# Will this change to a Trainium2 kernel pass its check?

The kernel runs 3 model parts in a row (opt, t5dec, granited) on the 8 cores of one Trainium2 chip. It is written with Tile and Bass and kept as a source tree under src/, which a build step joins into one file. The check builds it, runs it in the instruction-level simulator with the race detector on, and compares the outputs with a reference. The source before the change passes.

## The change

~~~diff
--- a/src/common/kit.py
+++ b/src/common/kit.py
@@ -17,14 +17,16 @@
     def tile(self, shape, dtype, tag):
         return self.arena.tile(shape, dtype, tag)
     def after(self, later, earlier):
+        if earlier is None:
+            return
         how = mybir.DependencyInfo(mybir.DependencyClass.Sync, mybir.DependencyReason.DATA)
         self.tc.add_manual_dep(later.ins, earlier.ins.name, how, reason="queue policy")
     def phase(self, ins):
         if self.pending:
             self.pending.pop(0)(ins)
-    def flush(self, ins):
+    def flush(self):
         while self.pending:
-            self.pending.pop(0)(ins)
+            self.pending.pop(0)(None)
     def claim(self, tag, count=1):
         if self.left[tag] < count:
             yield Until(lambda: self.left[tag] >= count)
--- a/src/granited/plan.py
+++ b/src/granited/plan.py
@@ -1,10 +1,10 @@
 from src.common.layout import plain_rows, weight_rows
 from src.common.names import P
 from src.common.stream import Load, empty, fine, whole
-from src.granited.config import BATCH, HEAD, LAYERS
-def loads(ins):
+from src.granited.config import BATCH, HEAD
+def loads(ins, layers):
     out = []
-    for layer in range(LAYERS):
+    for layer in layers:
         key = lambda *name: ("granite", layer, *name)
         w = lambda name: ins[f"granited_w_{name}"][layer]
         past = lambda n: ins[f"granited_{n}_past"][layer].rearrange("b o (p h) e -> p (b o) (h e)", h=2)
--- a/src/granited/stages.py
+++ b/src/granited/stages.py
@@ -33,8 +33,7 @@
     for half in range(2):
         turn = kit.arena.turn([BATCH, SEG, P])
         for g in range(SEG):
-            ins = kit.transpose(turn[:, g, :], every[:, half * SEG + g, :])
+            kit.transpose(turn[:, g, :], every[:, half * SEG + g, :])
         kit.copy(view[:, half], turn[:])
     kit.nc.sync.dma_start(out=out, in_=rows[:])
-    kit.flush(ins)
 
--- a/src/schedule.py
+++ b/src/schedule.py
@@ -20,7 +20,8 @@
 def loads(ins):
     out = opt_plan.attention_loads(ins, 0) + t5_plan.memory_loads(ins) + opt_plan.mlp_loads(ins, 0)
     out += opt_plan.attention_loads(ins, 1) + opt_plan.mlp_loads(ins, 1)
-    return out + t5_plan.loads(ins) + t5_plan.mlp_loads(ins) + granite_plan.loads(ins)
+    out += t5_plan.loads(ins) + t5_plan.mlp_loads(ins, "t5") + granite_plan.loads(ins, [0, 1])
+    return out + t5_plan.mlp_loads(ins, "t5 all") + granite_plan.loads(ins, [2])
 def later(act, when):
     yield Wait(when)
     act()
@@ -53,11 +54,12 @@
         weave.add(memory.prepare(kit, second.memory, stream), 2.5)
         weave.add(t5.take(kit, second, given), -2)
         weave.add(run_ahead(kit, second, stream, given), -2)
-        weave.add(t5.decoder(kit, second, stream, given, outs[1]), -3)
+        weave.add(t5.decoder(kit, second, stream, given, outs[1]), -1)
         for i in range(GRANITE_LAYERS):
             weave.add(turn_keys(kit, stream, i, third), 20 + i)
         weave.add(more_slots(stream, given), -4)
         weave.add(granite.decode(kit, third, stream, given, outs[2]), -2)
         weave.run()
+        kit.flush()
     print(f"weave: {weave.now:.0f} us, PE idle {weave.idle:.0f}:", *weave.marks)
 
--- a/src/t5dec/attention.py
+++ b/src/t5dec/attention.py
@@ -28,7 +28,7 @@
     yield Wait(0.8)
     turned = yield from turn_columns(kit, rows[:], 4, "rows")
     yield Wait(0.8)
-    mixed = yield from attend(kit, -3, turned[:, 0:2, :], turned[:, 2:4, :], lambda b: values[:], P, 0)
+    mixed = yield from attend(kit, -1, turned[:, 0:2, :], turned[:, 2:4, :], lambda b: values[:], P, 0)
     return (yield from _output(kit, stream, "o", mixed))
 def cross_attention(kit, stream, every, memory):
     yield from stream.need(("t5", "cq"), ("t5", "co"))
@@ -43,6 +43,6 @@
     yield Wait(0.7)
     turned = yield from turn_columns(kit, rows[:], 2, "q")
     yield Wait(0.6)
-    mixed = yield from attend(kit, -3, turned[:], memory.keys[:], lambda b: memory.values[:, b, :], MEMORY)
+    mixed = yield from attend(kit, -1, turned[:], memory.keys[:], lambda b: memory.values[:, b, :], MEMORY)
     return (yield from _output(kit, stream, "co", mixed))
 
--- a/src/t5dec/mlp.py
+++ b/src/t5dec/mlp.py
@@ -3,16 +3,17 @@
 from src.common.names import BF16, P
 from src.common.weave import Wait
 from src.t5dec.config import DOWN_LOADS, GATE_LOADS, HIDDEN
+WHO = "t5 all"
 PIECES = ((0, 320), (320, 640))
 def _weights(stream, name):
-    tiles = [stream.get("t5", name, i) for i in range(len(GATE_LOADS))]
+    tiles = [stream.get(WHO, name, i) for i in range(len(GATE_LOADS))]
     def of(j, cols):
         h, g = j // 8, j % 8
         i = next(i for i, (a, b) in enumerate(GATE_LOADS) if a <= g < b)
         return tiles[i][:, g - GATE_LOADS[i][0], h, cols]
     return of
 def mlp(kit, stream, every):
-    yield from stream.need(*(("t5", n, i) for n in ("gate", "up", "down") for i in range(3)))
+    yield from stream.need(*((WHO, n, i) for n in ("gate", "up", "down") for i in range(3)))
     gate, up = _weights(stream, "gate"), _weights(stream, "up")
     yield from kit.claim("hid")
     hid = kit.tile([P, HIDDEN], BF16, "hid")
@@ -25,18 +26,18 @@
         kit.release("acc", 2)
     for i in range(len(GATE_LOADS)):
         for n in ("gate", "up"):
-            stream.done("t5", n, i)
+            stream.done(WHO, n, i)
     yield Wait(4.5)
     yield from kit.claim("hidT")
     turned = yield from turn_columns(kit, hid[:], HIDDEN // P, "hidT")
     yield Wait(0.7)
     down = []
     for i, (a, b) in enumerate(DOWN_LOADS):
-        tile = stream.get("t5", "down", i)
+        tile = stream.get(WHO, "down", i)
         down += [tile[:, k, :] for k in range(b - a)]
     part = yield from partial_rows(kit, lambda k: turned[:, k, :], down)
     for i in range(len(DOWN_LOADS)):
-        stream.done("t5", "down", i)
+        stream.done(WHO, "down", i)
     kit.release("hid")
     kit.release("hidT")
     return part
--- a/src/t5dec/plan.py
+++ b/src/t5dec/plan.py
@@ -13,13 +13,13 @@
     out.append(fine(("t5", "cq"), weight_rows(w("cq")), 2))
     out.append(fine(("t5", "co"), plain_rows(w("co")), 2))
     return out
-def mlp_loads(ins):
+def mlp_loads(ins, who):
     w = lambda name: ins[f"t5dec_w_{name}"]
     out = []
     for i, (a, b) in enumerate(GATE_LOADS):
         for n in ("gate", "up"):
-            out.append(fine(("t5", n, i), weight_rows(w(n))[:, a:b], 2))
+            out.append(fine((who, n, i), weight_rows(w(n))[:, a:b]))
     for i, (a, b) in enumerate(DOWN_LOADS):
-        out.append(fine(("t5", "down", i), plain_rows(w("down"))[:, a:b], 2))
+        out.append(fine((who, "down", i), plain_rows(w("down"))[:, a:b]))
     return out
 
~~~

## Review

The diff changes after and flush in src/common/kit.py, so that flush passes None to each pending callable and after returns early on None. This read is to show the whole class: what fills pending, and how claim and release count.

~~~text
$ cat -n src/common/kit.py | sed -n '1,75p'
1	from concourse import mybir
2	from src.common.arena import ACC, ATT, PLAN, Arena
3	from src.common.consts import Consts
4	from src.common.names import ACT
5	from src.common.weave import Until, Weave
6	class Kit:
7	    def __init__(self, tc, stack):
8	        self.tc, self.nc = tc, tc.nc
9	        self.weave = Weave()
10	        self.nc.scalar.preload_act_table_set("natural_log_exp_and_others")
11	        self.arena = Arena(tc, stack)
12	        self.const = Consts(self.nc, self.arena.const)
13	        self.exchange = self.stream = None
14	        self.pending = []
15	        self.busy = {"act": 0.0, "dve": 0.0}
16	        self.left = {"acc": ACC[1], "att": ATT[1]} | {tag: PLAN[tag][2] for tag in ("hid", "hidT", "prob", "prob_small", "turn", "turn_small")}
17	    def tile(self, shape, dtype, tag):
18	        return self.arena.tile(shape, dtype, tag)
19	    def after(self, later, earlier):
20	        how = mybir.DependencyInfo(mybir.DependencyClass.Sync, mybir.DependencyReason.DATA)
21	        self.tc.add_manual_dep(later.ins, earlier.ins.name, how, reason="queue policy")
22	    def phase(self, ins):
23	        if self.pending:
24	            self.pending.pop(0)(ins)
25	    def flush(self, ins):
26	        while self.pending:
27	            self.pending.pop(0)(ins)
28	    def claim(self, tag, count=1):
29	        if self.left[tag] < count:
30	            yield Until(lambda: self.left[tag] >= count)
31	        self.left[tag] -= count
32	    def release(self, tag, count=1):
33	        self.left[tag] += count
34	    def spend(self, name, size):
35	        self.busy[name] += 0.19 + size / 1200 if name == "act" else 0.08 + size / 960
36	    def pick(self, size):
37	        cost = {"act": 0.19 + size / 1200, "dve": 0.08 + size / 960}
38	        name = min(cost, key=lambda e: self.busy[e] + cost[e])
39	        self.busy[name] += cost[name]
40	        return name
41	    def copy(self, out, in_):
42	        size = 1
43	        for n in in_.shape[1:]:
44	            size *= n
45	        if self.pick(size) == "act":
46	            return self.nc.scalar.activation(out, in_, ACT.Copy)
47	        return self.nc.vector.tensor_copy(out, in_)
48	    def transpose(self, out, in_):
49	        rows = in_.shape[0]
50	        return self.nc.tensor.transpose(out, in_, self.const.ident[0:rows, 0:rows])
~~~

The read did not show what fills pending; flush pops each entry and calls it with the instruction. From those names, which lines in src/ append to pending, call phase, flush or after, and so may now receive None?

~~~text
$ grep -rnE 'pending|\.phase\(|flush|\.after\(|add_manual_dep' src
src/common/kit.py:14:        self.pending = []
src/common/kit.py:21:        self.tc.add_manual_dep(later.ins, earlier.ins.name, how, reason="queue policy")
src/common/kit.py:23:        if self.pending:
src/common/kit.py:24:            self.pending.pop(0)(ins)
src/common/kit.py:25:    def flush(self, ins):
src/common/kit.py:26:        while self.pending:
src/common/kit.py:27:            self.pending.pop(0)(ins)
src/common/few.py:31:            kit.phase(ins)
src/common/own.py:76:        kit.pending.append(lambda ins: kit.after(kit.nc.sync.dma_start(out=out, in_=rows), ins))
src/common/own.py:77:    kit.pending.append(send)
src/common/exchange.py:40:        self.kit.after(self.cc.last_trigger, behind)
src/granited/stages.py:39:    kit.flush(ins)
~~~

The grep showed a nested pair: own.py line 76 appends a lambda and line 77 appends send; few.py line 31 is the phase call. This read follows line 77: what does send do with its argument, and which tiles feed the delayed output DMA?

~~~text
$ cat -n src/common/own.py | sed -n '25,82p'
25	def inverse_root(kit, view, eps, tag="col"):
26	    log = kit.tile(list(view.shape), F32, tag)
27	    kit.nc.scalar.activation(log[:], view, ACT.Ln, bias=kit.const.column(eps))
28	    root = kit.tile(list(view.shape), F32, tag)
29	    kit.nc.scalar.activation(root[:], log[:], ACT.Exp, scale=-0.5)
30	    return root
31	def means(kit, x, sums, first):
32	    nc = kit.nc
33	    if first:
34	        nc.vector.reduce_sum(sums[:, 0:1], x[:], axis=AX.X)
35	    square = kit.tile([P, FEATS], BF16, "half")
36	    nc.scalar.activation(square[:], x[:], ACT.Square, accum_out=sums[:, 1:2])
37	    yield Wait(1.0 if first else SUMMED)
38	    stats = kit.arena.turn([P, 2], F32)
39	    lhs = kit.const.token_mean[:].rearrange("p t g -> p (t g)")
40	    nc.tensor.matmul(stats[:], lhsT=lhs, rhs=sums[:], start=True, stop=True)
41	    return stats
42	def layer_norm(kit, x, sums, gain, bias, eps, first=False):
43	    nc = kit.nc
44	    stats = yield from means(kit, x, sums, first)
45	    got = kit.tile([P, 2], F32, "col")
46	    nc.vector.tensor_copy(got[:], stats[:])
47	    spread = kit.tile([P, 1], F32, "col")
48	    nc.vector.scalar_tensor_tensor(spread[:], got[:, 0:1], got[:, 0:1], got[:, 1:2], ALU.mult, ALU.subtract, reverse1=True)
49	    rstd = inverse_root(kit, spread[:], eps)
50	    mid = kit.tile([P, FEATS], F32, "mid")
51	    nc.vector.scalar_tensor_tensor(mid[:], x[:], got[:, 0:1], gain, ALU.subtract, ALU.mult)
52	    h = kit.tile([P, FEATS], BF16, "half")
53	    nc.vector.scalar_tensor_tensor(h[:], mid[:], rstd[:, 0:1], bias, ALU.mult, ALU.add)
54	    yield Wait(SCALED)
55	    return h
56	def rms_norm(kit, x, sums, gain, eps, first=False):
57	    stats = yield from means(kit, x, sums, first)
58	    rstd = inverse_root(kit, stats[:, 1:2], eps)
59	    h = kit.tile([P, FEATS], BF16, "half")
60	    kit.nc.vector.scalar_tensor_tensor(h[:], x[:], rstd[:, 0:1], gain, ALU.mult, ALU.mult)
61	    yield Wait(SCALED)
62	    return h
63	def share(kit, h, chain, wait=None):
64	    turn = kit.arena.turn([P, 2, P])
65	    for half in range(2):
66	        kit.transpose(turn[:, half, :], h[:, half:FEATS:2])
67	    mine = kit.tile([P, FEATS], BF16, "half")
68	    kit.copy(mine[:].rearrange("q (t h g) -> q h t g", t=OWN, h=2), turn[:].rearrange("q h (t g) -> q h t g", t=OWN))
69	    yield Pe(2 * TURN)
70	    every = kit.exchange.gather(chain, mine)
71	    yield Wait((wait or GATHER) + TURNED)
72	    return every
73	def publish(kit, y, out, at):
74	    def send(ins):
75	        rows = kit.exchange.gather_rows(y, at, ins)
76	        kit.pending.append(lambda ins: kit.after(kit.nc.sync.dma_start(out=out, in_=rows), ins))
77	    kit.pending.append(send)
~~~

The grep put the only other use of after, with an argument named behind, in src/common/exchange.py line 40. This read is to show who passes behind, whether None can reach it, and which semaphores and queues the exchange drives.

~~~text
$ cat -n src/common/exchange.py | sed -n '1,80p'
1	from src.common.layout import FEATS
2	from src.common.names import BF16, CORES, GROUPS, P
3	SEMS = 56
4	CHAINS = 3
5	SMALL = 512
6	class Exchange:
7	    def __init__(self, kit, stack, rows):
8	        self.kit = kit
9	        self.every = [kit.tile([P, CORES, FEATS], BF16, "every") for _ in range(CHAINS)]
10	        self.recv = [kit.tile([P, CORES, FEATS], BF16, "recv") for _ in range(CHAINS)]
11	        self.every32 = kit.tile([P, CORES, SMALL // CORES], BF16, "every32")
12	        self.recv32 = kit.tile([P, CORES, SMALL // CORES], BF16, "recv32")
13	        self.rows = kit.nc.dram_tensor("gathered_rows", [rows, CORES * FEATS], BF16)
14	        tiles = [*self.every, *self.recv, self.every32, self.recv32]
15	        outs = [tile[:] for tile in tiles] + [self.rows[:, :]]
16	        self.cc = stack.enter_context(kit.tc.collective(replica_groups=GROUPS, shared_outs=outs, sems=SEMS))
17	        self.used = 0
18	    def _send(self, out, in_, **word):
19	        sem = self.cc.sems[self.used]
20	        self.used += 1
21	        inc = self.cc.remote_dma_broadcast_einops(out, in_, remote_sem=sem, **word)
22	        self.cc.wait_inc(sem, inc, acquire=[out])
23	    def scatter(self, chain, part):
24	        recv = self.recv[chain]
25	        self._send(recv[:], part[:], rearrange="R (S t) (g f) -> S (t g) R f", sizes=dict(t=16, g=8, f=256))
26	        return recv
27	    def gather(self, chain, mine):
28	        every = self.every[chain]
29	        self._send(every[:], mine[:], repeat="R p c -> S p R c")
30	        return every
31	    def scatter32(self, part):
32	        self._send(self.recv32[:], part, rearrange="R p (S c) -> S p R c")
33	        return self.recv32
34	    def gather32(self, mine):
35	        self._send(self.every32[:], mine[:], repeat="R p c -> S p R c")
36	        return self.every32
37	    def gather_rows(self, y, at, behind):
38	        rows = self.rows[at : at + P, :]
39	        self._send(rows, y[:], repeat="R (t g) f -> S (R t) (g f)", sizes=dict(t=16, g=8))
40	        self.kit.after(self.cc.last_trigger, behind)
41	        return rows
~~~

send hands its argument to gather_rows as behind (own.py 75, exchange.py 37-40), so a None from flush drops the dependency on the trigger, and line 76 on the output DMA. Open hazards: that lost order, queue blocking, and tile slots under the new load order. What do the schedule's weave tasks, load order and flush position look like?

~~~text
$ cat -n src/schedule.py | sed -n '1,66p'
1	from src.common.arena import AFTER_OPT
2	from src.common.exchange import Exchange
3	from src.common.kit import Kit
4	from src.common.names import ENGINE
5	from src.common.stream import Stream
6	from src.common.weave import Until, Wait
7	from src.granited import plan as granite_plan
8	from src.granited import stages as granite
9	from src.granited.cache import turn_keys
10	from src.granited.config import LAYERS as GRANITE_LAYERS
11	from src.granited.state import GraniteState
12	from src.opt import plan as opt_plan
13	from src.opt import stages as opt
14	from src.opt.config import CHUNKS
15	from src.opt.state import OptState
16	from src.t5dec import memory
17	from src.t5dec import plan as t5_plan
18	from src.t5dec import stages as t5
19	from src.t5dec.first import run_ahead
20	def loads(ins):
21	    out = opt_plan.attention_loads(ins, 0) + t5_plan.memory_loads(ins) + opt_plan.mlp_loads(ins, 0)
22	    out += opt_plan.attention_loads(ins, 1) + opt_plan.mlp_loads(ins, 1)
23	    return out + t5_plan.loads(ins) + t5_plan.mlp_loads(ins) + granite_plan.loads(ins)
24	def later(act, when):
25	    yield Wait(when)
26	    act()
27	def share_few(second, third):
28	    third.finish()
29	    second.few = third.few
30	def more_slots(stream, given):
31	    yield Until(lambda: given.get("done") == CHUNKS)
32	    stream.give(AFTER_OPT)
33	def run(tc, stack, ins, outs):
34	    kit = Kit(tc, stack)
35	    stream = kit.stream = Stream(kit)
36	    stream.add(loads(ins))
37	    first = OptState(kit, ins)
38	    kit.exchange = Exchange(kit, stack, outs[0].shape[0] + outs[1].shape[0])
39	    small = kit.nc.gpsimd
40	    first.load_rest(kit.nc.scalar)
41	    second = t5.T5State(kit, ins, small)
42	    third = GraniteState(kit, ins, small)
43	    stream.pump()
44	    given = {}
45	    weave = kit.weave
46	    weave.note = lambda: f"/{stream.next}+{len(stream.free)}"
47	    with tc.manual_schedule(engines={ENGINE.PE, ENGINE.Activation, ENGINE.DVE, ENGINE.SP}):
48	        first.begin()
49	        for finish, when in ((first.finish, 12.0), (second.finish, 25.0), (lambda: share_few(second, third), 30.0)):
50	            weave.add(later(finish, when), -3)
51	        for c in range(CHUNKS):
52	            weave.add(opt.chunk(kit, first, stream, c, outs[0], given), c)
53	        weave.add(memory.prepare(kit, second.memory, stream), 2.5)
54	        weave.add(t5.take(kit, second, given), -2)
55	        weave.add(run_ahead(kit, second, stream, given), -2)
56	        weave.add(t5.decoder(kit, second, stream, given, outs[1]), -3)
57	        for i in range(GRANITE_LAYERS):
58	            weave.add(turn_keys(kit, stream, i, third), 20 + i)
59	        weave.add(more_slots(stream, given), -4)
60	        weave.add(granite.decode(kit, third, stream, given, outs[2]), -2)
61	        weave.run()
62	    print(f"weave: {weave.now:.0f} us, PE idle {weave.idle:.0f}:", *weave.marks)
~~~

exchange.py 18-22 and 37-41 showed one broadcast and one wait_inc per row gather. The diff adds a second set of T5 MLP loads, each with one use, between granite layers 0 and 1 and granite layer 2; the ring is in src/common/stream.py. How are slots assigned and refilled there, and can need for a later entry wait on an earlier one for ever?

~~~text
$ cat -n src/common/stream.py | sed -n '1,80p'
1	from src.common.arena import SLOT, SLOTS
2	from src.common.names import BF16, P
3	from src.common.weave import At, Until
4	RUN = 512
5	RATE = 0.25
6	DELAY = 3.0
7	class Load:
8	    def __init__(self, key, shape, parts, uses=1, run=None):
9	        self.key, self.shape, self.parts, self.uses, self.run = key, shape, parts, uses, run
10	        self.tile, self.slot, self.arrives = None, None, 0.0
11	    @property
12	    def size(self):
13	        size = 1
14	        for n in self.shape:
15	            size *= n
16	        return size
17	def whole(key, view, uses=1):
18	    half = view.shape[1] // 2
19	    parts = [(lambda t, s=s: t[:, s], view[:, s]) for s in (slice(0, half), slice(half, view.shape[1])) if s.start < s.stop]
20	    return Load(key, list(view.shape[1:]), parts, uses)
21	def fine(key, view, uses=1):
22	    a, rest = view.shape[1], list(view.shape[2:])
23	    cut = RUN // 2
24	    if len(rest) == 2 and rest[1] == cut:
25	        parts = [(lambda t, h=h: t[:, :, h], view[:, :, h]) for h in range(rest[0])]
26	    else:
27	        names = " ".join(f"d{i}" for i in range(len(rest)))
28	        fold = lambda t, i: t[:, i].rearrange(f"p {names} -> p ({names})").rearrange("p (n c) -> p n c", c=cut)
29	        parts = [(lambda t, i=i: fold(t, i), fold(view, i)) for i in range(a)]
30	    return Load(key, [a, *rest], parts, uses, RUN)
31	def empty(key, shape, uses=1):
32	    return Load(key, shape, [], uses)
33	class Stream:
34	    def __init__(self, kit):
35	        self.kit = kit
36	        self.loads, self.by_key, self.next = [], {}, 0
37	        self.free = list(range(SLOTS))
38	        self.arrived = {}
39	        self.queued = 0.0
40	    def add(self, loads):
41	        for one in loads:
42	            self.by_key[one.key] = one
43	            self.loads.append(one)
44	    def pump(self):
45	        while self.next < len(self.loads) and self.free:
46	            self._start(self.loads[self.next], self.free.pop(0))
47	            self.next += 1
48	    def _start(self, one, at):
49	        size = one.size
50	        assert 2 * size <= SLOT, one.key
51	        names = [f"d{i}" for i in range(len(one.shape))]
52	        slot = self.kit.tile([P, SLOT // 2], BF16, f"w{at}")
53	        one.slot = at
54	        one.tile = slot[:, 0:size].rearrange(f"p ({' '.join(names)}) -> p {' '.join(names)}", **dict(zip(names, one.shape)))
55	        if one.parts:
56	            self._issue(one, at, slot)
57	            self.queued = max(self.queued, self.kit.weave.now) + 2e-6 * P * size / RATE
58	            one.arrives = self.queued + DELAY
59	    def _issue(self, one, at, slot):
60	        tc, nc = self.kit.tc, self.kit.nc
61	        if at not in self.arrived:
62	            self.arrived[at] = tc.alloc_semaphore(f"slot{at}")
63	        arrived = self.arrived[at]
64	        how = dict(max_dma_last_dim=one.run) if one.run else {}
65	        with tc.tile_critical(name=f"load{at}", done={(arrived, 16 * len(one.parts)): [slot]}):
66	            for select, view in one.parts:
67	                nc.sync.dma_start(out=select(one.tile), in_=view, **how).then_inc(arrived, 16)
68	    def loaded(self, *key):
69	        return self.by_key[key].tile is not None
70	    def need(self, *keys):
71	        if not all(self.loaded(*key) for key in keys):
72	            yield Until(lambda: all(self.loaded(*key) for key in keys))
73	        yield At(max(self.by_key[key].arrives for key in keys))
74	    def get(self, *key):
75	        assert self.loaded(*key), f"{key} is not loaded: the ring is too small for the order of stages"
76	        return self.by_key[key].tile
77	    def done(self, *key):
78	        one = self.by_key[key]
79	        one.uses -= 1
80	        assert one.uses >= 0, key
~~~

The diff removes the flush at the end of the output stage in src/granited/stages.py line 39. What precedes that line, does granite's output DMA on the sync queue stand before or after the published ones, and which tile does it read?

~~~text
$ cat -n src/granited/stages.py | sed -n '1,40p'
1	from src.common.few import evacuated, own_blocks, scaled, settle, squares
2	from src.common.layout import SEG
3	from src.common.names import BF16, P, WIDTH
4	from src.common.weave import Pe, Until
5	from src.granited.attention import attention
6	from src.granited.config import ADD, BATCH, LAYERS
7	from src.granited.mlp import mlp
8	def decode(kit, state, stream, before, out):
9	    yield Until(lambda: before.get("x") is not None)
10	    every = before["x"]
11	    x = None
12	    for layer in range(LAYERS):
13	        h, square = scaled(kit, every, state.gain(0, layer)), squares(kit, every)
14	        x = own_blocks(kit, state.few, every) if x is None else x
15	        yield Until(lambda: state.turned > layer)
16	        yield from stream.need(*(("granite", layer, n) for n in ("q", "kv", "values", "o")))
17	        kit.weave.mark(f"a{layer}")
18	        yield from kit.claim("att", 2)
19	        part = evacuated(kit, attention(kit, state, stream, layer, h, square))
20	        yield Pe(10.0)
21	        x, every = yield from settle(kit, x, part, ADD)
22	        h, square = scaled(kit, every, state.gain(1, layer)), squares(kit, every)
23	        yield from stream.need(*(("granite", layer, n, i) for n in ("gate", "up", "down") for i in range(2)))
24	        kit.weave.mark(f"m{layer}")
25	        yield from kit.claim("att", 2)
26	        part = evacuated(kit, mlp(kit, state, stream, layer, h, square))
27	        yield Pe(8.0)
28	        x, every = yield from settle(kit, x, part, ADD)
29	    publish(kit, every, out)
30	def publish(kit, every, out):
31	    rows = kit.tile([BATCH, WIDTH], BF16, "part")
32	    view = rows[:].rearrange("b (g q h) -> b h g q", g=SEG, h=2)
33	    for half in range(2):
34	        turn = kit.arena.turn([BATCH, SEG, P])
35	        for g in range(SEG):
36	            ins = kit.transpose(turn[:, g, :], every[:, half * SEG + g, :])
37	        kit.copy(view[:, half], turn[:])
38	    kit.nc.sync.dma_start(out=out, in_=rows[:])
39	    kit.flush(ins)
~~~

The diff changes the priority of t5.decoder from -3 to -1 in the weave and the key names of its MLP weights. Where in src/t5dec/stages.py does the decoder publish, and which tile does it pass as y?

~~~text
$ cat -n src/t5dec/stages.py | sed -n '1,75p'
1	from src.common import own
2	from src.common.arena import AFTER_CROSS, AFTER_T5
3	from src.common.consts import spread_vectors
4	from src.common.few import FEW
5	from src.common.layout import BLOCKS, FEATS, OWN, SEG
6	from src.common.names import BF16, F32, P
7	from src.common.weave import Until
8	from src.t5dec import attention
9	from src.t5dec.config import EPS, VECTORS
10	from src.t5dec.memory import Memory
11	from src.t5dec.mlp import mlp
12	CHAIN = 0
13	ROWS = 384
14	class T5State:
15	    def __init__(self, kit, ins, dma):
16	        self.kit = kit
17	        views = [ins[f"t5dec_{v}"].unsqueeze(0) for v in VECTORS]
18	        vectors, self.finish_vectors = spread_vectors(kit, views, "t5_vectors", "raw_t5", dma)
19	        self.raw = vectors.raw
20	        self.gain = lambda name: vectors.tile[:, VECTORS.index(name), :]
21	        self.memory = Memory(kit)
22	        self.few = self.first = None
23	        self.begun = False
24	    def finish(self):
25	        kit, n = self.kit, len(VECTORS)
26	        self.finish_vectors()
27	        turn = kit.arena.turn([P, n, 2, SEG])
28	        for i in range(n):
29	            for half in range(2):
30	                kit.transpose(turn[:, i, half, :], self.raw[:, i, half:FEATS:2])
31	        self.gains = kit.arena.const.tile([P, n, BLOCKS], BF16, name="t5_gains")
32	        kit.nc.vector.tensor_copy(self.gains[:], turn[:].rearrange("q n h g -> q n (h g)"))
33	        self.causal = kit.arena.const.tile([P, FEW], BF16, name="t5_causal")
34	        for head in range(P // FEW):
35	            kit.nc.vector.tensor_copy(self.causal[head * FEW : (head + 1) * FEW, :], kit.const.causal[0:FEW, 0:FEW])
36	    def turned_gain(self, name):
37	        return self.gains[:, VECTORS.index(name)]
38	def take(kit, state, before):
39	    yield Until(lambda: before.get(0) is not None)
40	    every = yield from own.share(kit, before[0], CHAIN, own.SOON)
41	    first = kit.tile([P, BLOCKS, FEW], BF16, "row32")
42	    given = every[:, 0 : FEW // OWN, :].rearrange("q r (t j) -> q j (r t)", j=BLOCKS)
43	    kit.nc.vector.tensor_copy(first[:], given)
44	    state.first = first[:]
45	def decoder(kit, state, stream, before, out):
46	    yield Until(lambda: state.begun)
47	    x = kit.tile([P, FEATS], F32, "x_late")
48	    kit.nc.vector.tensor_copy(x[:], before[0][:])
49	    sums = kit.tile([P, 2], F32, "col")
50	    h = yield from own.rms_norm(kit, x, sums, state.gain("g_a"), EPS, first=True)
51	    every = yield from own.share(kit, h, CHAIN)
52	    yield from stream.need(*(("t5", n) for n in "qkvo"))
53	    kit.weave.mark("self-all")
54	    part = yield from attention.self_attention(kit, stream, every)
55	    x, sums = yield from own.collect(kit, part, x, CHAIN, on_pe=True, tag="x_late")
56	    h = yield from own.rms_norm(kit, x, sums, state.gain("g_c"), EPS)
57	    every = yield from own.share(kit, h, CHAIN)
58	    kit.weave.mark("cross-all")
59	    part = yield from attention.cross_attention(kit, stream, every, state.memory)
60	    stream.give(AFTER_CROSS)
61	    x, sums = yield from own.collect(kit, part, x, CHAIN, on_pe=True, tag="x_late")
62	    h = yield from own.rms_norm(kit, x, sums, state.gain("g_m"), EPS)
63	    every = yield from own.share(kit, h, CHAIN)
64	    kit.weave.mark("mlp-all")
65	    part = yield from mlp(kit, stream, every)
66	    stream.give(AFTER_T5)
67	    x, _ = yield from own.collect(kit, part, x, CHAIN, on_pe=True, tag="x_late")
68	    y = kit.tile([P, FEATS], BF16, "half")
69	    kit.nc.vector.tensor_copy(y[:], x[:])
70	    kit.weave.mark("t5-done")
71	    own.publish(kit, y, out, ROWS)
~~~

Stages line 68 puts y in a tile tagged half, and own.py 74-77 reads it only when a later pop calls send; the removed granite flush had let granite's end drain pending. stream.give of AFTER_CROSS and AFTER_T5 hands out places. What does src/common/arena.py place where, how many half buffers rotate, and which places overlap?

~~~text
$ cat -n src/common/arena.py | sed -n '1,80p'
1	from src.common.names import BF16, F32, P
2	KB = 1024
3	SLOT = 8 * KB
4	SLOTS = 13
5	PLAN = {}
6	_at = 0
7	def _place(**tags):
8	    global _at
9	    for tag, (size, bufs) in tags.items():
10	        PLAN[tag] = (_at, size, bufs)
11	        _at += size * bufs
12	def _share(tag, over, size, bufs, skip=0):
13	    PLAN[tag] = (PLAN[over][0] + skip, size, bufs)
14	_place(**{f"w{i}": (SLOT, 1) for i in range(SLOTS)})
15	_place(every=(4 * KB, 3), recv=(4 * KB, 3), every32=(KB, 1), recv32=(KB, 1))
16	_place(part=(4 * KB, 2))
17	_place(opt_early=(2 * KB, 1), opt_late=(4 * KB, 1), opt_up_bias=(2 * KB, 1))
18	_place(opt_k=(1536, 1), opt_v=(1536, 1), x=(KB, 4))
19	_place(prob=(2 * KB, 2), turn=(2 * KB, 2), mem_keys=(4 * KB, 1), mem_values=(4 * KB, 1))
20	_place(hid=(2 * KB, 2), hidT=(2 * KB, 2), rows=(KB, 2), q=(512, 3), mixed=(512, 2), t5_vectors=(1536, 1))
21	_share("prob_small", "prob", 768, 5)
22	_share("turn_small", "turn", 768, 5)
23	_share("raw_late", "mem_keys", 4 * KB, 1)
24	_share("raw_early", "mem_values", 2 * KB, 1)
25	_place(row32=(KB, 6))
26	_share("mem_turned", "row32", 4 * KB, 1)
27	_share("raw_granite", "row32", 3 * KB, 1)
28	_share("raw_t5", "row32", 1536, 1, 3 * KB)
29	_share("x_raw", "row32", 1536, 1, 4 * KB + 512)
30	_share("gate", "opt_k", 1280, 5)
31	_place(x_late=(KB, 2), own32=(512, 8), mid=(KB, 2), half=(512, 6), col=(64, 24))
32	_late = iter(range(SLOTS, SLOTS + 7))
33	def _slots(*places):
34	    out = []
35	    for over, skip in places:
36	        out.append(next(_late))
37	        _share(f"w{out[-1]}", over, SLOT, 1, skip)
38	    return out
39	AFTER_OPT = _slots(("every", 4 * KB), ("recv", 4 * KB), ("opt_early", 0))
40	AFTER_CROSS = _slots(("prob", 0), ("mem_keys", 0))
41	AFTER_T5 = _slots(("hid", 0))
42	TOTAL = _at
43	BANK = 2 * KB
44	ACC, FEW, ATT, TURNS = (0, 3), (3, 1), (4, 2), (6, 2)
45	class Arena:
46	    def __init__(self, tc, stack):
47	        self.const = stack.enter_context(tc.sbuf_pool(name="const", bufs=1))
48	        self.bytes = stack.enter_context(tc.sbuf_pool(name="arena", bufs=1))
49	        self.banks = stack.enter_context(tc.psum_pool(name="banks", bufs=1))
50	    def tile(self, shape, dtype, tag):
51	        at, size, bufs = PLAN[tag]
52	        return self.bytes.tile(shape, dtype, name=tag, tag=tag, bufs=bufs, offset=at)
53	    def _bank(self, name, place, shape, dtype):
54	        first, count = place
55	        return self.banks.tile(shape, dtype, name=name, tag=name, bufs=count, offset=first * BANK)
56	    def acc(self, shape, dtype=F32):
57	        return self._bank("acc", ACC, shape, dtype)
58	    def few(self, shape, dtype=F32):
59	        return self._bank("few", FEW, shape, dtype)
60	    def att(self, shape, dtype=F32):
61	        return self._bank("att", ATT, shape, dtype)
62	    def turn(self, shape, dtype=BF16):
63	        return self._bank("turn", TURNS, shape, dtype)
~~~

Arena showed six half buffers, two part buffers, gate over opt_k, opt_v and x, and the late slots of AFTER_CROSS and AFTER_T5 over prob, mem_keys and hid. Hazards: rotation of half before a delayed send, part shared by T5 and granite, weight key uses. Which lines in src/ allocate, claim or release these, publish, settle, or finish T5 weights?

~~~text
$ grep -rnE '"(half|part|gate|x|x_late|prob|prob_small|hid)"(\)|, [0-9])|def publish|own\.publish|settle\(|begun|done\("t5|need\(.*"t5"|\.tile\(.*tag' src
src/common/gates.py:10:def gelu_gate(kit, out, gate, up, tag="gate"):
src/common/gates.py:13:    held, z = kit.tile(shape, F32, tag), kit.tile(shape, F32, tag)
src/common/gates.py:23:    x, z = (kit.tile(shape, F32, tag) for _ in range(2))
src/common/kit.py:18:        return self.arena.tile(shape, dtype, tag)
src/common/arena.py:21:_share("prob_small", "prob", 768, 5)
src/common/arena.py:40:AFTER_CROSS = _slots(("prob", 0), ("mem_keys", 0))
src/common/arena.py:41:AFTER_T5 = _slots(("hid", 0))
src/common/arena.py:52:        return self.bytes.tile(shape, dtype, name=tag, tag=tag, bufs=bufs, offset=at)
src/common/arena.py:55:        return self.banks.tile(shape, dtype, name=name, tag=name, bufs=count, offset=first * BANK)
src/common/consts.py:43:    raw = kit.tile([SEG, total, FEATS], BF16, raw_tag)
src/common/few.py:59:def settle(kit, x, part, add):
src/common/own.py:7:def collect(kit, part, x, chain, bias=None, on_pe=False, tag="x"):
src/common/own.py:21:    new = kit.tile([P, FEATS], F32, tag)
src/common/own.py:26:    log = kit.tile(list(view.shape), F32, tag)
src/common/own.py:28:    root = kit.tile(list(view.shape), F32, tag)
src/common/own.py:35:    square = kit.tile([P, FEATS], BF16, "half")
src/common/own.py:52:    h = kit.tile([P, FEATS], BF16, "half")
src/common/own.py:59:    h = kit.tile([P, FEATS], BF16, "half")
src/common/own.py:67:    mine = kit.tile([P, FEATS], BF16, "half")
src/common/own.py:73:def publish(kit, y, out, at):
src/common/matmul.py:22:    part = kit.tile([P, WIDTH], BF16, "part")
src/common/matmul.py:38:    out = kit.tile([P, count, P], BF16, tag)
src/t5dec/stages.py:23:        self.begun = False
src/t5dec/stages.py:46:    yield Until(lambda: state.begun)
src/t5dec/stages.py:47:    x = kit.tile([P, FEATS], F32, "x_late")
src/t5dec/stages.py:52:    yield from stream.need(*(("t5", n) for n in "qkvo"))
src/t5dec/stages.py:55:    x, sums = yield from own.collect(kit, part, x, CHAIN, on_pe=True, tag="x_late")
src/t5dec/stages.py:61:    x, sums = yield from own.collect(kit, part, x, CHAIN, on_pe=True, tag="x_late")
src/t5dec/stages.py:67:    x, _ = yield from own.collect(kit, part, x, CHAIN, on_pe=True, tag="x_late")
src/t5dec/stages.py:68:    y = kit.tile([P, FEATS], BF16, "half")
src/t5dec/stages.py:71:    own.publish(kit, y, out, ROWS)
src/t5dec/first.py:46:        stream.done("t5", n)
src/t5dec/first.py:63:    stream.done("t5", "o")
src/t5dec/first.py:68:    stream.done("t5", "cq")
src/t5dec/first.py:70:    prob = kit.tile([P, MEMORY], BF16, "prob")
src/t5dec/first.py:82:    stream.done("t5", "co")
src/t5dec/first.py:96:            stream.done("t5", n, i)
src/t5dec/first.py:108:        stream.done("t5", "down", i)
src/t5dec/first.py:115:    yield from stream.need(*(("t5", n) for n in "qkvo"))
src/t5dec/first.py:120:    x, every = yield from settle(kit, x, part, 1.0)
(78 lines in all)
~~~

Own.py shows half at lines 35, 52, 59, 67 and T5's y at stages 68; the visible first.py lines match the t5 keys; the listing is cut at 40 of 78 lines. Exchange.py 21-22, 40 uses remote_dma_broadcast_einops, wait_inc and last_trigger. Which lines in lib/concourse order triggers and waits if the manual dependency is absent?

~~~text
$ grep -rnE 'last_trigger|def wait_inc|def remote_dma_broadcast_einops|def add_manual_dep|_prev_trigger|last_wait|trigger_dma|def collective\(' lib/concourse
(library or docs, not printed)
~~~

The grep pointed to lib/concourse/tile.py 638, 715, 727 and 952-1008: text there says that, for a send that names its local_sem, a manual edge on last_trigger carries only the send's own waits. How do sends stay ordered by that text, and which orders does T5's row gather lose when flush passes None?

~~~text
$ cat -n lib/concourse/tile.py | sed -n '624,703p'
(library or docs, not printed)
~~~

tile.py 632-638 showed that without a local semaphore Tile tracks a send's completion with its own semaphore, and exchange.py 21 passes none; those lines did not show wait_inc's body. Remaining open: phase timing, part rotation, and readers of the prob places. Does the changed kernel pass the check with these weighed?

## Verdict

1. The change puts T5's decoder at -1, gives its MLP a second set of loads behind granite layers 0 and 1, and moves flush after weave.run, with None for the instruction.
2. Manual edges: kit.after ordered the trigger (exchange.py 40) and output DMA (own.py 76) behind a given instruction, marked queue policy. None removes them. Data order has its own source: wait_inc with acquire on rows (exchange.py 22) precedes the DMA. tile.py 632-638 ties the untracked case to local_sem, which line 21 does not pass. The body of wait_inc was not read.
3. Flush: send appends its DMA while the while loop runs, so both pops happen (own.py 74-77, kit.py 26-27). T5 may now finish after granite; the new flush follows both.
4. y lies in one of six half buffers (arena.py 31). Stages 68 allocates it last in the decoder. Opt's pending y tiles meet a later decoder, likely less rotation pressure; the pops in few.py were not read, so this is open.
5. Loads: each T5 MLP key now has one use, with visible first.py lines on t5 and mlp.py on t5 all. The ring fills in list order, and granite layers 0 and 1 likely free slots for the nine T5 loads.
6. Open: part rotation between T5 and granite, and the late place over prob and turn. A later decoder likely leaves these safe. The lost edges weigh most and likely only affect speed.

Forecast: passes.

## The check

~~~text
tile_stack_opt_t5dec_granited.py: 36 modules, 1719 lines
Relative error of output 0 in the simulator: 5.101e-03
Relative error of output 1 in the simulator: 6.587e-03
Relative error of output 2 in the simulator: 7.566e-03
1 passed
~~~

## What the pass rests on

The check passed. With None from flush, T5's output DMA has no manual edge, so its wait for the peers' arrivals comes from acquire=[out] in exchange.py line 22. What does wait_inc in tile.py do with its acquire list?

~~~text
$ cat -n lib/concourse/tile.py | sed -n '726,804p'
(library or docs, not printed)
~~~

Alongside wait_inc, the send itself matters: exchange.py line 21 passes rows as the remote output. Does the send in tile.py record a write of rows on this core, so that the output DMA would wait for the trigger even without acquire?

~~~text
$ cat -n lib/concourse/tile.py | sed -n '952,1010p'
(library or docs, not printed)
~~~

The wait_inc docstring in lib/concourse/tile.py says that a core's later accesses to the acquire buffers, be they reads or writes, wait for the arrivals, while for the acquire_for_writing buffers its later writes wait and its reads do not; the lines read did not show whether the send orders a local DMA. Does T5's output DMA stay safe if its read of rows loses the arrival wait while the count stays announced?

When flush passes None, kit.after adds no edge to T5's output DMA from own.py line 76, which reads the DRAM rows that the peers write. Its wait for their arrivals comes from acquire=[out] in exchange.py. The patch moves that buffer to acquire_for_writing just for a row gather whose behind is None. The same count stays announced, but a read is no longer held, so the DMA should read rows while the peers' writes have not landed.

~~~diff
--- a/src/common/exchange.py
+++ b/src/common/exchange.py
@@ -15,11 +15,12 @@
         outs = [tile[:] for tile in tiles] + [self.rows[:, :]]
         self.cc = stack.enter_context(kit.tc.collective(replica_groups=GROUPS, shared_outs=outs, sems=SEMS))
         self.used = 0
-    def _send(self, out, in_, **word):
+    def _send(self, out, in_, held=True, **word):
         sem = self.cc.sems[self.used]
         self.used += 1
         inc = self.cc.remote_dma_broadcast_einops(out, in_, remote_sem=sem, **word)
-        self.cc.wait_inc(sem, inc, acquire=[out])
+        how = {"acquire" if held else "acquire_for_writing": [out]}
+        self.cc.wait_inc(sem, inc, **how)
     def scatter(self, chain, part):
         recv = self.recv[chain]
         self._send(recv[:], part[:], rearrange="R (S t) (g f) -> S (t g) R f", sizes=dict(t=16, g=8, f=256))
@@ -36,7 +37,7 @@
         return self.every32
     def gather_rows(self, y, at, behind):
         rows = self.rows[at : at + P, :]
-        self._send(rows, y[:], repeat="R (t g) f -> S (R t) (g f)", sizes=dict(t=16, g=8))
+        self._send(rows, y[:], held=behind is not None, repeat="R (t g) f -> S (R t) (g f)", sizes=dict(t=16, g=8))
         self.kit.after(self.cc.last_trigger, behind)
         return rows
 
~~~

The build likely succeeds and the simulated run fails with a data race on gathered_rows between a peer's broadcast write and T5's output DMA; a complaint of uninitialized rows is the less likely form.

~~~text
tile_stack_opt_t5dec_granited.py: 36 modules, 1720 lines
E   concourse.bass_interp.WorkerRaceCondition: Worker process crashed during simulation: 1 (exit code 1), 2 (exit code 1), 3 (exit code 1), 4 (exit code 1), 5 (exit code 1), 6 (exit code 1), 7 (exit code 1), 8 (exit code 1)
E   Worker 1 raised bass_rust.RaceCondition: Multi-core race on gathered_rows: prior op issued by core 0, current op issued by core 0 (detected on core 0)
E   READ(gathered_rows) without proper synchronization with prior op WRITE(gathered_rows) that updates collective_52_88 to 2, but this READ only waited on collective_52_88 >= 0. The current op is SDMA packets on HWDGE queue of SP (qSPDynamicHW) engines 0,1,2,3,4,5,6,7,8,9,10,11,12,13,14,15 (#215 on engine 0).
E   Prior Instruction I-6239 :  PL RemoteDMABroadcastHostgenTriggerAnt wait:S[DVE_88]>=584 out=[dt.bfloat16@gathered_rows_set+786432:[[1, 1], [1, 262144]]] in=[dt.bfloat16@half_6237_set:[[256, 128], [1, 256]]] contiguous_bytes=512 remote_sem=153 remote_sem_name=collective_52_88 local_sem_update=SyncUpdate(sync_type='semaphore', id=196, ant_name='DMAHOSTGEN1_88', update_mode='sem-add-imm', update_value=16, update_reg=None) src_stride_d=0 src_stride_i=262144 src_stride_j=0 dst_stride_s=65536 dst_stride_i=512 dst_stride_j=0 dim_i=128 dim_j=1 dst_shared=False cce=0 cce_dtype=0 replica_group_size=8 port_peer_only=False  layer=timed_kernel
E   Current Instruction I-6241 :  SP DMACopy wait:S[DMAHW7_88]>=16 out=[dt.bfloat16@out_1_set:[[16384, 16], [1, 16384]]] in=[dt.bfloat16@gathered_rows_set+786432:[[16384, 16], [1, 16384]]] queue=qSPDynamicHW mode=Copy oob_is_err=True cce_op=AluOpType.bypass single_packet=False ant_dge_precooked=False  update:S[DMAHW7_88]+=16 layer=timed_kernel
E   Prior WRITE AP: PhysicalAccessPattern(ap=[[256, 128], [1, 256]], offset=786432, dtype=dt.bfloat16, dynamic_ap_info=None, memref='gathered_rows', memsetref='gathered_rows_set', shape_register=None, bass_ap=None)
E   Current READ AP: PhysicalAccessPattern(ap=[[16384, 16], [1, 16384]], offset=786432, dtype=dt.bfloat16, dynamic_ap_info=None, memref='gathered_rows', memsetref='gathered_rows_set', shape_register=None, bass_ap=None)
E   Shadow view of prior WRITE:2760
E   Shadow view of current READ:2761
E   Prior Instruction Traceback:
E     File "test_sim_stack_opt_t5dec_granited.py", line 1161, in test_tile_stack_opt_t5dec_granited
E       _rtest()
E     File "test_sim_stack_opt_t5dec_granited.py", line 867, in test_tile_stack_opt_t5dec_granited
E       _ret = tile_stack_opt_t5dec_granited_kernel(tc, ins, outs)
E     File "src/main.py:11, in tile_stack_opt_t5dec_granited_kernel
E       schedule__run(tc, stack, views, [out[:, :] for out in outs])
E     File "src/schedule.py:63, in schedule__run
E       kit.flush()
E     File "src/common/kit.py:29, in flush
E       self.pending.pop(0)(None)
E     File "src/common/own.py:75, in send
E       rows = kit.exchange.gather_rows(y, at, ins)
E     File "src/common/exchange.py:40, in gather_rows
E       self._send(rows, y[:], held=behind is not None, repeat="R (t g) f -> S (R t) (g f)", sizes=dict(t=16, g=8))
E     File "src/common/exchange.py:21, in _send
E       inc = self.cc.remote_dma_broadcast_einops(out, in_, remote_sem=sem, **word)
E     File "concourse/tile.py", line 989, in remote_dma_broadcast_einops
E     File "concourse/bass.py", line 830, in remote_dma_broadcast_einops
E   Current Instruction Traceback:
E     File "test_sim_stack_opt_t5dec_granited.py", line 1161, in test_tile_stack_opt_t5dec_granited
E       _rtest()
E     File "test_sim_stack_opt_t5dec_granited.py", line 867, in test_tile_stack_opt_t5dec_granited
E       _ret = tile_stack_opt_t5dec_granited_kernel(tc, ins, outs)
E     File "src/main.py:11, in tile_stack_opt_t5dec_granited_kernel
E       schedule__run(tc, stack, views, [out[:, :] for out in outs])
E     File "src/schedule.py:63, in schedule__run
E       kit.flush()
E     File "src/common/kit.py:29, in flush
...
E     File "src/common/own.py:76, in <lambda>
E       kit.pending.append(lambda ins: kit.after(kit.nc.sync.dma_start(out=out, in_=rows), ins))
E   caused by RuntimeError: in instruction I-6241: OpDebugInfo(OpDebugInfoData { op_name: None, tensorizer_id: None, filename: Some("tile_stack_opt_t5dec_granited.py"), lineno: Some(553), bass_funcname: Some("common_own__publish.<locals>.send.<locals>.<lambda>"), kernel_name: Some("test_tile_stack_opt_t5dec_granited:timed_kernel"), 
E   (The other workers' errors are in this exception's `raised`, and on stderr.)
1 failed
~~~

## Why

With None from flush in src/common/kit.py, kit.after adds no manual edge to T5's row gather or to its output DMA on SP's queue. The DMA's read of gathered_rows still has the arrival wait declared by acquire=[out] in src/common/exchange.py. The changed kernel passed; with that buffer moved to acquire_for_writing for gathers given None, the race detector reported the broadcast's WRITE, which updates collective_52_88 to 2, against the DMA's READ, which waited on it only for >= 0. The runs do not isolate the load order, the decoder's priority, or the rotation of half and part. To carry away: with gather_rows' rows in acquire the kernel passed, and with T5's rows in acquire_for_writing instead, its output DMA raced with the broadcast.

Read before the verdict: src/common/kit.py:1-75, src/common/own.py:25-82, src/common/exchange.py:1-80, src/schedule.py:1-66, src/common/stream.py:1-80, src/granited/stages.py:1-40, src/t5dec/stages.py:1-75, src/common/arena.py:1-80, lib/concourse/tile.py:624-703.
